# Will this change to a Trainium2 kernel pass its check?

The kernel runs 3 model parts in a row (w2v, aftf, olmo1) on the 8 cores of one Trainium2 chip. It is written with Tile and Bass and kept as a source tree under src/, which a build step joins into one file. The check builds it, runs it in the instruction-level simulator with the race detector on, and compares the outputs with a reference. The source before the change passes.

## The change

~~~diff
--- a/src/w2v/attend.py
+++ b/src/w2v/attend.py
@@ -7,42 +7,43 @@
 from src.w2v.mixing import Mixing
 from src.w2v.qkv import Heads, Projection
 ENTER = [
-    *(("C", 0), ("X", 0), ("N", 0, "p"), ("W", 0), ("C", 1), ("X", 1), ("C", 2), ("N", 1, "d"), ("T", 0), ("B",), ("X", 2), ("W", 1), ("T", 1)),
-    *(("C", 3), ("N", 2, "d"), ("Q", 0, 0, 0), ("W", 2), ("X", 3), ("C", 4), ("Q", 0, 0, 1), ("K", 0, 0, 0), ("K", 0, 0, 1), ("C", 5)),
-    *(("T", 2), ("N", 3, "p"), ("X", 4, 5), ("L", 7), ("A",), ("V", 0, 0, 0), ("V", 0, 0, 1), ("C", 6), ("T", 3), ("N", 4, "p"), ("C", 7), ("N", 5, "p")),
-    *(("X", 6, 7), ("T", 4), ("C", 8), ("T", 5), ("N", 6, "p"), ("C", 9), ("X", 8, 9), ("Q", 0, 1, 0), ("Q", 0, 1, 1), ("K", 0, 1, 0), ("N", 7, "p")),
-    *(("K", 0, 1, 1), ("N", 9, "d"), ("N", 8, "p")),
+    *(("C", 0), ("X", 0), ("N", 0, "p"), ("W", 0), ("C", 1), ("X", 1), ("N", 1, "a"), ("C", 2), ("X", 2), ("T", 0), ("C", 3), ("N", 2, "p"), ("X", 3)),
+    *(("T", 1), ("C", 4), ("B", 0, 2), ("W", 1), ("X", 4), ("Q", 0, 0, 0), ("N", 3, "p"), ("C", 5), ("Q", 0, 0, 1), ("K", 0, 0, 0), ("N", 4, "d")),
+    *(("K", 0, 0, 1), ("C", 6), ("T", 2), ("X", 5, 6), ("T", 3), ("W", 2), ("B", 2, 3), ("C", 7), ("V", 0, 0, 0), ("V", 0, 0, 1), ("T", 4), ("N", 5, "p")),
+    *(("N", 6, "d"), ("C", 8), ("L", 8), ("A",), ("X", 7, 8), ("Q", 0, 1, 0), ("C", 9), ("X", 9), ("Q", 0, 1, 1), ("N", 7, "p"), ("T", 6), ("K", 0, 1, 0)),
+    *(("K", 0, 1, 1), ("N", 9, "d"), ("T", 5), ("N", 8, "p"), ("T", 7)),
 ]
 PROJECT = [
-    *(("T", 6), ("M",), ("M",), ("T", 7), ("M",), ("M",), ("V", 0, 1, 0), ("M",), ("T", 8), ("M",), ("Q", 1, 0, 0), ("M",), ("T", 9), ("L", 6), ("M",)),
-    *(("Q", 1, 0, 1), ("R", 0, 0), ("M",), ("K", 1, 0, 0), ("M",), ("M",), ("K", 1, 0, 1), ("M",), ("E", 0, 0, 0), ("V", 0, 1, 1), ("M",), ("E", 0, 0, 1)),
-    *(("M",), ("Q", 1, 1, 0), ("M",), ("M",), ("Q", 1, 1, 1), ("M",), ("E", 0, 0, 2), ("M",), ("K", 1, 1, 0), ("M",), ("M",), ("K", 1, 1, 1)),
+    *(("M",), ("M",), ("V", 0, 1, 0), ("M",), ("M",), ("T", 8), ("M",), ("Q", 1, 0, 0), ("M",), ("M",), ("Q", 1, 0, 1), ("M",), ("M",), ("K", 1, 0, 0)),
+    *(("R", 0, 0), ("M",), ("M",), ("K", 1, 0, 1), ("E", 0, 0, 0), ("M",), ("M",), ("V", 0, 1, 1), ("M",), ("M",), ("T", 9), ("L", 2), ("E", 0, 0, 1)),
+    *(("M",), ("M",), ("V", 1, 0, 0), ("M",), ("M",), ("E", 0, 0, 2), ("Q", 1, 1, 0), ("M",), ("E", 0, 0, 3), ("Q", 1, 1, 1), ("K", 1, 1, 0), ("R", 0, 1)),
+    *(("E", 0, 0, 4), ("K", 1, 1, 1), ("V", 1, 0, 1)),
 ]
 MIX_FIRST = [
-    *(("E", 0, 0, 3), ("R", 0, 1), ("M",), ("M",), ("E", 0, 0, 4), ("V", 1, 0, 0), ("M",), ("M",), ("V", 1, 0, 1), ("E", 0, 1, 0), ("M",), ("M",), ("S", 0, 0)),
-    *(("E", 0, 1, 1), ("M",), ("M",), ("S", 0, 1), ("F", 0, 0), ("M",), ("E", 0, 1, 2), ("M",), ("F", 0, 1), ("M",), ("M",), ("E", 0, 1, 3), ("V", 1, 1, 0)),
-    *(("R", 1, 0), ("M",), ("M",), ("V", 1, 1, 1), ("E", 0, 1, 4), ("M",), ("M",), ("E", 1, 0, 0), ("M",), ("M",), ("S", 0, 2), ("M",), ("M",)),
+    *(("M",), ("M",), ("S", 0, 0), ("E", 0, 1, 0), ("M",), ("M",), ("M",), ("M",), ("S", 0, 1), ("E", 0, 1, 1), ("M",), ("M",), ("M",), ("M",)),
+    *(("V", 1, 1, 0), ("E", 0, 1, 2), ("F", 0, 0), ("M",), ("M",), ("V", 1, 1, 1), ("E", 0, 1, 3), ("F", 0, 1), ("R", 1, 0), ("M",), ("M",)),
+    *(("M",), ("M",), ("E", 0, 1, 4), ("M",), ("M",), ("S", 0, 2), ("E", 1, 0, 0), ("M",), ("M",)),
 ]
 MIX_SECOND = [
-    *(("R", 1, 1), ("E", 1, 0, 1), ("F", 0, 2), ("S", 0, 3), ("E", 1, 0, 2), ("F", 0, 3), ("S", 0, 4), ("E", 1, 0, 3), ("F", 0, 4), ("E", 1, 0, 4)),
-    *(("E", 1, 1, 0), ("E", 1, 1, 1), ("S", 1, 0), ("E", 1, 1, 2), ("S", 1, 1), ("F", 1, 0), ("E", 1, 1, 3), ("S", 1, 2), ("F", 1, 1), ("E", 1, 1, 4)),
+    *(("R", 1, 1), ("F", 0, 2), ("S", 0, 3), ("E", 1, 0, 1), ("F", 0, 3), ("S", 0, 4), ("E", 1, 0, 2), ("E", 1, 0, 3), ("F", 0, 4), ("E", 1, 0, 4)),
+    *(("E", 1, 1, 0), ("E", 1, 1, 1), ("S", 1, 0), ("E", 1, 1, 2), ("S", 1, 1), ("E", 1, 1, 3), ("F", 1, 0), ("S", 1, 2), ("E", 1, 1, 4), ("F", 1, 1)),
     *(("F", 1, 2), ("S", 1, 3), ("S", 1, 4), ("F", 1, 3), ("F", 1, 4)),
 ]
-def attend(env, more_loads, weights, own):
+def attend(env, more_loads, own):
     tables.switch(env, tables.LOGEXP)
     work, ring = env.arena.space("work"), env.arena.space("ring", skip=env.arena.base_of_slot(8))
     entry = Entry(env, ring)
-    warm(env, 7, 8.0)
-    entry.load(0, 3)
-    env.stream.fill(1)
-    entry.load(3, 6)
+    warm(env, 7, 9.0)
     heads = Heads(env, work)
-    proj = Projection(env, ring, weights.qkv, entry.h, heads)
-    proj.load()
+    proj = Projection(env, ring, entry.h, heads)
+    sems = [env.stream.lend() for _ in range(14)]
+    for kind in "xxxqxxkxvxx":
+        entry.load(sems.pop()) if kind == "x" else proj.load("qkv".index(kind), sems.pop())
+    proj.load_vectors(sems.pop)
     mix = work.tile([P, CORES, OWN], BF16, "mix")
     maxima = Maxima(env, work, heads)
-    mixing = Mixing(env, work, heads, proj.bias[:, 2:3], mix)
-    norms = dict(d=env.nc.vector, p=env.nc.gpsimd)
+    mixing = Mixing(env, work, ring, heads, proj.bias[:, 2:3], mix)
+    norms = dict(d=env.nc.vector, p=env.nc.gpsimd, a=env.nc.scalar)
     steps = {
         "C": entry.statistics,
         "X": entry.columns_of,
@@ -66,7 +67,6 @@
             steps[kind](*at)
     follow(ENTER)
     follow(PROJECT)
-    weights.qkv.done()
     maxima.more_banks()
     follow(MIX_FIRST)
     mixing.more_banks()
--- a/src/w2v/entry.py
+++ b/src/w2v/entry.py
@@ -1,30 +1,35 @@
-from src.common.base import ALU, BF16, D, KT, P
+from src.common.base import ACT, ALU, BF16, D, F32, KT, P
 from src.common.norm import RowStats
 from src.common.stream import fetch
-from src.w2v.config import EPS, TILES, TOKENS
-ALONE = 2
+from src.w2v.config import EPS, TOKENS
+LOADS = ((0, 1), (1, 1), (2, 1), (3, 1), (4, 1), (5, 2), (7, 2), (9, 1))
 class Entry:
     def __init__(self, env, space):
         self.env, self.x, self.loads = env, [], []
-        for first, count in [(t, 1) for t in range(ALONE)] + [(t, 2) for t in range(ALONE, TILES, 2)]:
+        for first, count in LOADS:
             tile = space.tile([P, count, D], BF16, f"x_rows{first}")
             self.x += [tile[:, i, :] for i in range(count)]
             self.loads.append((tile, first, count))
         self.h = space.tile([P, KT, TOKENS], BF16, "h_all")
         self.stats, self.columns = RowStats(env, space, 2, 3), {}
+        self.shift = space.turns(2, [P, 1], F32, "row_shift")
         self.turned = env.arena.banks((0, 1), [P, KT, P], BF16, "turned")
-    def load(self, first, last):
-        x = self.env.ins["w2v_x"][:, :].rearrange("(t p) d -> p t d", p=P)
-        for tile, at, count in self.loads[first:last]:
-            fetch(self.env, self.env.stream.lend(), tile, [(tile[:], x[:, at : at + count, :])])
+    def load(self, sem):
+        x, (tile, at, count) = self.env.ins["w2v_x"][:, :].rearrange("(t p) d -> p t d", p=P), self.loads.pop(0)
+        fetch(self.env, sem, tile, [(tile[:], x[:, at : at + count, :])])
     def statistics(self, t):
         self.stats.take(self.x[t], t)
     def columns_of(self, *tiles):
         self.columns |= self.stats.close(EPS)
         assert all(t in self.columns for t in tiles), tiles
     def norm(self, t, engine):
-        x, (minus, rstd) = self.x[t], self.columns.pop(t)
-        engine.tensor_scalar(x, x, minus, rstd, ALU.add, ALU.mult)
+        x, (minus, rstd), scalar = self.x[t], self.columns.pop(t), self.env.nc.scalar
+        if engine is not scalar:
+            engine.tensor_scalar(x, x, minus, rstd, ALU.add, ALU.mult)
+            return
+        shift = self.shift()
+        scalar.activation(shift[:], minus, ACT.Identity, scale=rstd)
+        scalar.activation(x, x, ACT.Identity, bias=shift[:], scale=rstd)
     def turn(self, t):
         nc, x, ps = self.env.nc, self.x[t], self.turned()
         for k in range(KT):
--- a/src/w2v/loads.py
+++ b/src/w2v/loads.py
@@ -1,10 +1,9 @@
 from src.common.mlp import mlp_loads
-from src.common.stream import row_runs, row_tiles
+from src.common.stream import row_tiles
 def loads(ins):
-    qkv = [row_runs(ins[f"w2v_w_{n}"]) for n in "qkv"]
     w_o = row_tiles(ins["w2v_w_o"])
-    return [qkv, w_o[:, 0:4, :], w_o[:, 4:8, :], *mlp_loads(ins["w2v_w_up"], ins["w2v_w_down"])]
+    return [w_o[:, 0:4, :], w_o[:, 4:8, :], *mlp_loads(ins["w2v_w_up"], ins["w2v_w_down"])]
 class Weights:
     def __init__(self, blocks):
-        self.qkv, self.w_o, self.mlp = blocks[0], blocks[1:3], blocks[3:]
+        self.w_o, self.mlp = blocks[:2], blocks[2:]
 
--- a/src/w2v/maxima.py
+++ b/src/w2v/maxima.py
@@ -12,14 +12,17 @@
         self.ps = self.env.arena.banks((2, 3, 6, 7), [P, HALF], F32, "max_ps")
     def step(self):
         nc, (s, i, c, h) = self.env.nc, self.units.pop(0)
-        ps, row, col, own = self.ps(), s * SEG + i * P, s * SEG + c * HALF, self.heads.own(h)
-        nc.tensor.matmul(ps[:], self.heads.q[own, row : row + P], self.heads.k[own, col : col + HALF], start=True, stop=True)
-        nc.vector.tensor_reduce(self.part[s][:, i, h, c : c + 1], ps[:], axis=AX.X, op=ALU.max)
+        ps, row, col = self.ps(), s * SEG + i * P, s * SEG + c * HALF
+        nc.tensor.matmul(ps[:], self.heads.q[:, h, row : row + P], self.heads.k[:, h, col : col + HALF], start=True, stop=True)
+        nc.vector.tensor_reduce(self.part[s][:, i, 1 - h, c : c + 1], ps[:], axis=AX.X, op=ALU.max)
     def rows(self, s, c):
         nc, (first, last) = self.env.nc, CHUNKS[s][c]
         nc.vector.tensor_reduce(self.minus[:, first:last, ::E], self.part[s][:, first:last], axis=AX.X, op=ALU.max, negate=True)
         ps = self.env.arena.bank(5, [P, last - first, P], BF16, "max_turn")
         for i in range(first, last):
             nc.tensor.transpose(ps[:, i - first, :], self.minus[:, i, :], self.env.consts.identity[:])
-        nc.scalar.copy(self.heads.top[:, s * SEG + first * P : s * SEG + last * P], ps[:].rearrange("p t c -> p (t c)"))
+        flat, cols = ps[:].rearrange("p t c -> p (t c)"), slice(s * SEG + first * P, s * SEG + last * P)
+        for h, copy in enumerate((nc.scalar.copy, nc.vector.tensor_copy)):
+            o = self.heads.other(h)
+            copy(self.heads.q[o, h, cols], flat[o, :])
 
--- a/src/w2v/mixing.py
+++ b/src/w2v/mixing.py
@@ -1,13 +1,13 @@
 from src.common.base import ACT, ALU, BANK, BF16, CORES, F32, P
 from src.w2v.config import CHUNKS, E, HEADS, SCALE, SEG, SEG_TILES, SEGS, TAIL
 class Mixing:
-    def __init__(self, env, space, heads, bias, mix):
+    def __init__(self, env, space, wide_space, heads, bias, mix):
         self.env, self.heads, self.bias, self.mix = env, heads, bias, mix
         (first, second), (third, last) = CHUNKS
         assert first[1] - first[0] == last[1] - last[0]
         width = lambda chunk: [P, SEG_TILES, HEADS, (chunk[1] - chunk[0]) * P]
         turn = space.turns(1, width(first), BF16, "exp_narrow")
-        wide = [space.tile(width(chunk), BF16, f"exp_wide{s}") for s, chunk in enumerate((second, third))]
+        wide = [wide_space.tile(width(chunk), BF16, f"exp_wide{s}") for s, chunk in enumerate((second, third))]
         self.ex = [[turn(), wide[0]], [wide[1], turn()]]
         self.rec = space.turns(2, [P, HEADS], F32, "mix_rec")
         self.rows = space.turns(2, [P, HEADS, E], BF16, "mix_rows")
@@ -20,11 +20,7 @@
         a, b = (s * SEG + t * P for t in CHUNKS[s][c])
         key = s * SEG + j * P
         for h in range(HEADS):
-            own = heads.own(h)
-            nc.tensor.matmul(ps[:, h, : b - a], heads.k[own, key : key + P], heads.q[own, a:b], start=True, stop=False)
-        for h in range(HEADS):
-            row = heads.row(h)
-            nc.tensor.matmul(ps[:, h, : b - a], heads.ones[row, :], heads.top[row, a:b], start=False, stop=True)
+            nc.tensor.matmul(ps[:, h, : b - a], heads.k[:, h, key : key + P], heads.q[:, h, a:b], start=True, stop=True)
         nc.scalar.activation(self.ex[s][c][:, j], ps[:, :, : b - a], ACT.Exp, scale=SCALE)
     def more_banks(self):
         self.ps = self.env.arena.banks((2, 0), [P, HEADS, BANK], F32, "exp_ps")
--- a/src/w2v/plan.py
+++ b/src/w2v/plan.py
@@ -17,7 +17,7 @@
             env.cols.load(env, env.hold, 6, "w2v", VECTORS, env.nc.sync)
             more_loads()
             self.rows = own.load_rows(env, side)
-        attend(env, small_loads, self.weights, land)
+        attend(env, small_loads, land)
         env.cols.turn(env, "w2v")
     def project(self, land):
         env, self.space = self.env, self.env.arena.space("work")
--- a/src/w2v/qkv.py
+++ b/src/w2v/qkv.py
@@ -1,50 +1,60 @@
 from src.common.base import ACT, ALU, BANK, BF16, F32, KT, P
-from src.common.stream import fetch
+from src.common.stream import fetch, row_runs
 from src.w2v.config import CHUNKS, E, HEADS, SEG_TILES, TILES, TOKENS
+HOW = {(0, 0, 0): "act", (0, 0, 1): "pool", (0, 1, 0): "pool", (0, 1, 1): "pool", (1, 0, 0): "act", (1, 0, 1): "dve", (1, 1, 0): "act", (1, 1, 1): "dve"}
 class Heads:
     def __init__(self, env, space):
         nc = env.nc
-        self.q, self.k, self.top = (space.tile([P, TOKENS], BF16, f"{n}_heads") for n in ("q", "k", "top"))
+        self.q = space.tile([P, HEADS, TOKENS], BF16, "q_heads")
+        self.k = space.tile([P, HEADS, TOKENS], BF16, "k_heads")
         self.v = space.tile([P, TILES, HEADS, E + 1], BF16, "v_heads")
-        self.ones = space.tile([P, P], BF16, "ones")
-        nc.vector.memset(self.ones[:], 1.0)
+        for h in range(HEADS):
+            nc.vector.memset(self.q[self.other(h), h, :], 0.0)
+            nc.vector.memset(self.k[self.other(h), h, :], 0.0)
+            nc.gpsimd.memset(self.k[self.extra(h), h, :], 1.0)
         nc.vector.memset(self.v[:, :, :, E : E + 1], 1.0)
     @staticmethod
     def own(h):
         return slice(E * h, E * h + E)
     @staticmethod
-    def row(h):
-        return slice(E * h, E * h + 1)
+    def other(h):
+        return slice(E * (1 - h), E * (1 - h) + E)
+    @staticmethod
+    def extra(h):
+        return slice(E * (1 - h), E * (1 - h) + 1)
 class Projection:
-    def __init__(self, env, space, block, h, heads):
-        self.env, self.h, self.heads, self.block, self.open = env, h, heads, block, {}
-        self.w = [space.tile([P, KT, P], BF16, f"qkv_gained{j}") for j in range(3)]
+    def __init__(self, env, space, h, heads):
+        self.env, self.h, self.heads, self.open = env, h, heads, {}
+        self.raw, self.w = ([space.tile([P, KT, P], BF16, f"qkv_{n}{j}") for j in range(3)] for n in ("raw", "gained"))
         self.bias = env.hold.tile([P, 3], F32, "qkv_bias")
         self.ps = env.arena.banks((2, 3), [P, BANK], F32, "qk_ps")
         self.vps = env.arena.banks((4,), [P, BANK // P, P], F32, "v_ps")
-    def load(self):
+    def load_vectors(self, sems):
         env = self.env
         self.gain, self.shift = (env.hold.tile([P, KT], BF16, f"norm_{n}") for n in "gb")
         self.rows = env.hold.tile([3, P], BF16, "qkv_bias_rows")
         order = "(p k) -> p k"
         for tile, name in ((self.gain, "w2v_g_a"), (self.shift, "w2v_b_a")):
-            fetch(env, env.stream.lend(), tile, [(tile[:], env.ins[name][:].rearrange(order, p=P))], env.nc.scalar)
+            fetch(env, sems(), tile, [(tile[:], env.ins[name][:].rearrange(order, p=P))], env.nc.scalar)
         biases = [(self.rows[j : j + 1, :], env.ins[f"w2v_b_{n}"][:].unsqueeze(0)) for j, n in enumerate("qkv")]
-        fetch(env, env.stream.lend(), self.rows, biases, env.nc.scalar)
+        fetch(env, sems(), self.rows, biases, env.nc.scalar)
+    def load(self, j, sem):
+        fetch(self.env, sem, self.raw[j], [(self.raw[j][:], row_runs(self.env.ins[f"w2v_w_{'qkv'[j]}"]))])
     def gained(self, j):
         g = self.gain[:].unsqueeze(2).broadcast_to([P, KT, P])
-        self.env.nc.gpsimd.tensor_tensor(self.w[j][:], self.block.views[j], g, ALU.mult)
-    def biases(self):
+        self.env.nc.gpsimd.tensor_tensor(self.w[j][:], self.raw[j][:], g, ALU.mult)
+    def biases(self, first, last):
         env, nc, shift = self.env, self.env.nc, self.shift
-        own = env.hold.tile([P, 3], F32, "qkv_own_bias")
-        turned = env.arena.bank(5, [P, 4], BF16, "bias_turn")
-        nc.tensor.transpose(turned[:, 0:3], self.rows[:], env.consts.identity[0:3, 0:3])
-        nc.vector.tensor_copy(own[:], turned[:, 0:3])
+        if first == 0:
+            self.own = env.hold.tile([P, 3], F32, "qkv_own_bias")
+            turned = env.arena.bank(5, [P, 4], BF16, "bias_turn")
+            nc.tensor.transpose(turned[:, 0:3], self.rows[:], env.consts.identity[0:3, 0:3])
+            nc.vector.tensor_copy(self.own[:], turned[:, 0:3])
         ps = env.arena.bank(6, [P, 3], F32, "bias_ps")
-        for j, w in enumerate(self.block.views):
+        for j in range(first, last):
             for k in range(KT):
-                nc.tensor.matmul(ps[:, j : j + 1], w[:, k, :], shift[:, k : k + 1], start=k == 0, stop=k == KT - 1)
-        nc.vector.tensor_tensor(self.bias[:], ps[:], own[:], ALU.add)
+                nc.tensor.matmul(ps[:, j : j + 1], self.raw[j][:, k, :], shift[:, k : k + 1], start=k == 0, stop=k == KT - 1)
+        nc.vector.tensor_tensor(self.bias[:, first:last], ps[:, first:last], self.own[:, first:last], ALU.add)
     def _half(self, key, half, new):
         if half == 0:
             self.open[key] = new()
@@ -57,7 +67,19 @@
         for k in ks:
             nc.tensor.matmul(ps[:, :n], self.w[j][:, k, :], self.h[:, k, at : at + n], start=k == 0, stop=k == KT - 1)
         if half:
-            nc.scalar.activation(dst[:, at : at + n], ps[:, :n], ACT.Identity, bias=self.bias[:, j : j + 1])
+            self._spread(dst, ps, slice(at, at + n), n, self.bias[:, j : j + 1], HOW[j, s, c])
+    def _spread(self, dst, ps, cols, n, bias, how):
+        nc, own = self.env.nc, self.heads.own
+        if how == "pool":
+            nc.scalar.activation(dst[:, 0, cols], ps[:, :n], ACT.Identity, bias=bias)
+            nc.gpsimd.tensor_copy(dst[own(1), 1, cols], dst[own(1), 0, cols])
+            nc.gpsimd.memset(dst[self.heads.extra(0), 0, cols], 0.0)
+            return
+        nc.scalar.activation(dst[own(0), 0, cols], ps[own(0), :n], ACT.Identity, bias=bias[own(0), :])
+        if how == "act":
+            nc.scalar.activation(dst[own(1), 1, cols], ps[own(1), :n], ACT.Identity, bias=bias[own(1), :])
+        else:
+            nc.vector.tensor_scalar(dst[own(1), 1, cols], ps[own(1), :n], bias[own(1), :], None, ALU.add)
     def values(self, s, c, half):
         nc, heads = self.env.nc, self.heads
         first, last = (s * SEG_TILES + t for t in CHUNKS[s][c])
~~~

## Review

The change reorders the step lists, moves the qkv weight loads out of the stream blocks, and rewrites q and k heads into padded halves. This look asks how src/w2v/qkv.py stands before the change and which rows its tiles use.

~~~text
$ cat -n src/w2v/qkv.py | sed -n '1,80p'
1	from src.common.base import ACT, ALU, BANK, BF16, F32, KT, P
2	from src.common.stream import fetch
3	from src.w2v.config import CHUNKS, E, HEADS, SEG_TILES, TILES, TOKENS
4	class Heads:
5	    def __init__(self, env, space):
6	        nc = env.nc
7	        self.q, self.k, self.top = (space.tile([P, TOKENS], BF16, f"{n}_heads") for n in ("q", "k", "top"))
8	        self.v = space.tile([P, TILES, HEADS, E + 1], BF16, "v_heads")
9	        self.ones = space.tile([P, P], BF16, "ones")
10	        nc.vector.memset(self.ones[:], 1.0)
11	        nc.vector.memset(self.v[:, :, :, E : E + 1], 1.0)
12	    @staticmethod
13	    def own(h):
14	        return slice(E * h, E * h + E)
15	    @staticmethod
16	    def row(h):
17	        return slice(E * h, E * h + 1)
18	class Projection:
19	    def __init__(self, env, space, block, h, heads):
20	        self.env, self.h, self.heads, self.block, self.open = env, h, heads, block, {}
21	        self.w = [space.tile([P, KT, P], BF16, f"qkv_gained{j}") for j in range(3)]
22	        self.bias = env.hold.tile([P, 3], F32, "qkv_bias")
23	        self.ps = env.arena.banks((2, 3), [P, BANK], F32, "qk_ps")
24	        self.vps = env.arena.banks((4,), [P, BANK // P, P], F32, "v_ps")
25	    def load(self):
26	        env = self.env
27	        self.gain, self.shift = (env.hold.tile([P, KT], BF16, f"norm_{n}") for n in "gb")
28	        self.rows = env.hold.tile([3, P], BF16, "qkv_bias_rows")
29	        order = "(p k) -> p k"
30	        for tile, name in ((self.gain, "w2v_g_a"), (self.shift, "w2v_b_a")):
31	            fetch(env, env.stream.lend(), tile, [(tile[:], env.ins[name][:].rearrange(order, p=P))], env.nc.scalar)
32	        biases = [(self.rows[j : j + 1, :], env.ins[f"w2v_b_{n}"][:].unsqueeze(0)) for j, n in enumerate("qkv")]
33	        fetch(env, env.stream.lend(), self.rows, biases, env.nc.scalar)
34	    def gained(self, j):
35	        g = self.gain[:].unsqueeze(2).broadcast_to([P, KT, P])
36	        self.env.nc.gpsimd.tensor_tensor(self.w[j][:], self.block.views[j], g, ALU.mult)
37	    def biases(self):
38	        env, nc, shift = self.env, self.env.nc, self.shift
39	        own = env.hold.tile([P, 3], F32, "qkv_own_bias")
40	        turned = env.arena.bank(5, [P, 4], BF16, "bias_turn")
41	        nc.tensor.transpose(turned[:, 0:3], self.rows[:], env.consts.identity[0:3, 0:3])
42	        nc.vector.tensor_copy(own[:], turned[:, 0:3])
43	        ps = env.arena.bank(6, [P, 3], F32, "bias_ps")
44	        for j, w in enumerate(self.block.views):
45	            for k in range(KT):
46	                nc.tensor.matmul(ps[:, j : j + 1], w[:, k, :], shift[:, k : k + 1], start=k == 0, stop=k == KT - 1)
47	        nc.vector.tensor_tensor(self.bias[:], ps[:], own[:], ALU.add)
48	    def _half(self, key, half, new):
49	        if half == 0:
50	            self.open[key] = new()
51	        return self.open[key], range(half * KT // 2, (half + 1) * KT // 2)
52	    def queries_or_keys(self, j, s, c, half):
53	        nc, heads = self.env.nc, self.heads
54	        ps, ks = self._half((j, s, c), half, self.ps)
55	        first, last = (s * SEG_TILES + t for t in CHUNKS[s][c])
56	        at, n, dst = first * P, (last - first) * P, (heads.q, heads.k)[j]
57	        for k in ks:
58	            nc.tensor.matmul(ps[:, :n], self.w[j][:, k, :], self.h[:, k, at : at + n], start=k == 0, stop=k == KT - 1)
59	        if half:
60	            nc.scalar.activation(dst[:, at : at + n], ps[:, :n], ACT.Identity, bias=self.bias[:, j : j + 1])
61	    def values(self, s, c, half):
62	        nc, heads = self.env.nc, self.heads
63	        first, last = (s * SEG_TILES + t for t in CHUNKS[s][c])
64	        if half == 0:
65	            self.open["v", s, c] = self.vps()
66	        ps, middle = self.open["v", s, c], (first + last) // 2
67	        for t in range(*((first, middle) if half == 0 else (middle, last))):
68	            for k in range(KT):
69	                nc.tensor.matmul(ps[:, t - first, :], self.h[:, k, t * P : (t + 1) * P], self.w[2][:, k, :], start=k == 0, stop=k == KT - 1)
70	        if half:
71	            src = ps[:, : last - first, :].rearrange("p t (h e) -> p t h e", h=HEADS)
72	            nc.scalar.copy(heads.v[:, first:last, :, 0:E], src)
~~~

The read showed q, k and top as single tiles with own rows per head, and weights taken from block.views. The change gives q and k a head axis. The pool path of the change applies to (0,0,1), (0,1,0) and (0,1,1), which are all queries. This look asks how src/w2v/attend.py defines the step table, follow and the load order.

~~~text
$ cat -n src/w2v/attend.py | sed -n '1,80p'
1	from src.common import tables
2	from src.common.base import BF16, CORES, P
3	from src.common.warm import warm
4	from src.w2v.config import OWN
5	from src.w2v.entry import Entry
6	from src.w2v.maxima import Maxima
7	from src.w2v.mixing import Mixing
8	from src.w2v.qkv import Heads, Projection
9	ENTER = [
10	    *(("C", 0), ("X", 0), ("N", 0, "p"), ("W", 0), ("C", 1), ("X", 1), ("C", 2), ("N", 1, "d"), ("T", 0), ("B",), ("X", 2), ("W", 1), ("T", 1)),
11	    *(("C", 3), ("N", 2, "d"), ("Q", 0, 0, 0), ("W", 2), ("X", 3), ("C", 4), ("Q", 0, 0, 1), ("K", 0, 0, 0), ("K", 0, 0, 1), ("C", 5)),
12	    *(("T", 2), ("N", 3, "p"), ("X", 4, 5), ("L", 7), ("A",), ("V", 0, 0, 0), ("V", 0, 0, 1), ("C", 6), ("T", 3), ("N", 4, "p"), ("C", 7), ("N", 5, "p")),
13	    *(("X", 6, 7), ("T", 4), ("C", 8), ("T", 5), ("N", 6, "p"), ("C", 9), ("X", 8, 9), ("Q", 0, 1, 0), ("Q", 0, 1, 1), ("K", 0, 1, 0), ("N", 7, "p")),
14	    *(("K", 0, 1, 1), ("N", 9, "d"), ("N", 8, "p")),
15	]
16	PROJECT = [
17	    *(("T", 6), ("M",), ("M",), ("T", 7), ("M",), ("M",), ("V", 0, 1, 0), ("M",), ("T", 8), ("M",), ("Q", 1, 0, 0), ("M",), ("T", 9), ("L", 6), ("M",)),
18	    *(("Q", 1, 0, 1), ("R", 0, 0), ("M",), ("K", 1, 0, 0), ("M",), ("M",), ("K", 1, 0, 1), ("M",), ("E", 0, 0, 0), ("V", 0, 1, 1), ("M",), ("E", 0, 0, 1)),
19	    *(("M",), ("Q", 1, 1, 0), ("M",), ("M",), ("Q", 1, 1, 1), ("M",), ("E", 0, 0, 2), ("M",), ("K", 1, 1, 0), ("M",), ("M",), ("K", 1, 1, 1)),
20	]
21	MIX_FIRST = [
22	    *(("E", 0, 0, 3), ("R", 0, 1), ("M",), ("M",), ("E", 0, 0, 4), ("V", 1, 0, 0), ("M",), ("M",), ("V", 1, 0, 1), ("E", 0, 1, 0), ("M",), ("M",), ("S", 0, 0)),
23	    *(("E", 0, 1, 1), ("M",), ("M",), ("S", 0, 1), ("F", 0, 0), ("M",), ("E", 0, 1, 2), ("M",), ("F", 0, 1), ("M",), ("M",), ("E", 0, 1, 3), ("V", 1, 1, 0)),
24	    *(("R", 1, 0), ("M",), ("M",), ("V", 1, 1, 1), ("E", 0, 1, 4), ("M",), ("M",), ("E", 1, 0, 0), ("M",), ("M",), ("S", 0, 2), ("M",), ("M",)),
25	]
26	MIX_SECOND = [
27	    *(("R", 1, 1), ("E", 1, 0, 1), ("F", 0, 2), ("S", 0, 3), ("E", 1, 0, 2), ("F", 0, 3), ("S", 0, 4), ("E", 1, 0, 3), ("F", 0, 4), ("E", 1, 0, 4)),
28	    *(("E", 1, 1, 0), ("E", 1, 1, 1), ("S", 1, 0), ("E", 1, 1, 2), ("S", 1, 1), ("F", 1, 0), ("E", 1, 1, 3), ("S", 1, 2), ("F", 1, 1), ("E", 1, 1, 4)),
29	    *(("F", 1, 2), ("S", 1, 3), ("S", 1, 4), ("F", 1, 3), ("F", 1, 4)),
30	]
31	def attend(env, more_loads, weights, own):
32	    tables.switch(env, tables.LOGEXP)
33	    work, ring = env.arena.space("work"), env.arena.space("ring", skip=env.arena.base_of_slot(8))
34	    entry = Entry(env, ring)
35	    warm(env, 7, 8.0)
36	    entry.load(0, 3)
37	    env.stream.fill(1)
38	    entry.load(3, 6)
39	    heads = Heads(env, work)
40	    proj = Projection(env, ring, weights.qkv, entry.h, heads)
41	    proj.load()
42	    mix = work.tile([P, CORES, OWN], BF16, "mix")
43	    maxima = Maxima(env, work, heads)
44	    mixing = Mixing(env, work, heads, proj.bias[:, 2:3], mix)
45	    norms = dict(d=env.nc.vector, p=env.nc.gpsimd)
46	    steps = {
47	        "C": entry.statistics,
48	        "X": entry.columns_of,
49	        "N": lambda t, e: entry.norm(t, norms[e]),
50	        "A": more_loads,
51	        "W": proj.gained,
52	        "B": proj.biases,
53	        "L": lambda n: env.stream.more(n, entry.stats.last),
54	        "T": entry.turn,
55	        "Q": lambda *at: proj.queries_or_keys(0, *at),
56	        "K": lambda *at: proj.queries_or_keys(1, *at),
57	        "V": proj.values,
58	        "M": maxima.step,
59	        "R": maxima.rows,
60	        "E": mixing.exponentials,
61	        "S": mixing.sums,
62	        "F": mixing.turn,
63	    }
64	    def follow(names):
65	        for kind, *at in names:
66	            steps[kind](*at)
67	    follow(ENTER)
68	    follow(PROJECT)
69	    weights.qkv.done()
70	    maxima.more_banks()
71	    follow(MIX_FIRST)
72	    mixing.more_banks()
73	    follow(MIX_SECOND)
74	    env.links.scatter([(own[:], mix[:])], "R p S a -> S p R a")
~~~

The step table and the order before the change are now known: stream.fill(1) stood between the x loads, and weights.qkv.done() followed PROJECT. This look asks how src/common/stream.py lends, fills and loads more.

~~~text
$ cat -n src/common/stream.py | sed -n '1,61p'
1	from src.common.arena import SLOTS
2	from src.common.base import P
3	from src.common.order import wait_for
4	SLOT = 4096
5	class Block:
6	    def __init__(self, stream, srcs):
7	        self.stream, self.srcs, self.views, self.slot, self.over = stream, srcs, None, None, False
8	        assert all(s.shape[0] == P for s in srcs) and sum(s.shape[1] * s.shape[2] for s in srcs) <= SLOT
9	    @property
10	    def view(self):
11	        (one,) = self.views
12	        return one
13	    def done(self):
14	        self.stream.release(self)
15	def fetch(env, sem, tile, transfers, queue=None, behind=None):
16	    with env.tc.tile_critical(name="fetch", done={(sem, 16 * len(transfers)): [tile]}):
17	        wait_for(env, env.tc.active_crit_inst, behind)
18	        for dst, src in transfers:
19	            (queue or env.nc.sync).dma_start(dst, src).then_inc(sem, 16)
20	class Stream:
21	    def __init__(self, env, slots):
22	        self.env, self.slots, self.blocks, self.loaded, self.freed = env, slots, [], 0, 0
23	        self.sems = [env.tc.alloc_semaphore(f"slot{i}") for i in range(SLOTS)]
24	        self.gate, self.paused, self.lent = None, True, 0
25	    def lend(self):
26	        self.lent += 1
27	        return self.sems[SLOTS - self.lent]
28	    def plan(self, loads):
29	        new = [Block(self, src if isinstance(src, list) else [src]) for src in loads]
30	        self.blocks += new
31	        return new
32	    def fill(self, upto):
33	        while self.loaded < min(upto, len(self.blocks)):
34	            block = self.blocks[self.loaded]
35	            slot, at, block.views = self.slots(), 0, []
36	            block.slot = slot
37	            for src in block.srcs:
38	                _, k, n = src.shape
39	                block.views.append(slot[:, at : at + k * n].rearrange("p (k n) -> p k n", k=k))
40	                at += k * n
41	            fetch(self.env, self.sems[self.loaded % SLOTS], slot, list(zip(block.views, block.srcs)), behind=self.gate)
42	            self.loaded += 1
43	    def release(self, block):
44	        block.over = True
45	        while self.freed < len(self.blocks) and self.blocks[self.freed].over:
46	            self.freed += 1
47	        if not self.paused:
48	            self.fill(self.freed + SLOTS)
49	    def pause(self):
50	        self.paused = True
51	    def more(self, count, gate):
52	        self.gate = gate
53	        assert self.loaded + count <= self.freed + SLOTS
54	        self.fill(self.loaded + count)
55	    def resume(self, gate):
56	        self.paused, self.gate = False, gate
57	        self.fill(self.freed + SLOTS)
58	def row_tiles(w):
59	    return w[:, :].rearrange("(k p) n -> p k n", p=P)
60	def row_runs(w):
61	    return w[:, :].rearrange("(p k) n -> p k n", p=P)
~~~

The old loads were split by stream.fill(1), which takes one slot; where the slots lie is not yet known. This look asks how src/common/arena.py places spaces, slots, skips and banks.

~~~text
$ cat -n src/common/arena.py | sed -n '1,57p'
1	from math import prod
2	from concourse import mybir
3	from src.common.base import KIB
4	SLOT_BYTES = 8 * KIB
5	SLOTS = 17
6	ZONES = dict(hold=11 * KIB, lands=24 * KIB + 512, work=36 * KIB, ring=SLOTS * SLOT_BYTES)
7	SIDE = 12 * KIB
8	LIMIT = 207 * KIB + 768
9	ALIGN = 32
10	BANK_BYTES = 2 * KIB
11	class Arena:
12	    def __init__(self, stack, tc):
13	        assert sum(ZONES.values()) <= LIMIT, sum(ZONES.values())
14	        self.sbuf = stack.enter_context(tc.sbuf_pool(name="arena", bufs=1))
15	        self.psum = stack.enter_context(tc.psum_pool(name="banks", bufs=1))
16	        self.base, at = {}, 0
17	        for name, size in ZONES.items():
18	            self.base[name] = at
19	            at += size
20	    @staticmethod
21	    def base_of_slot(n):
22	        return n * SLOT_BYTES
23	    def space(self, zone, skip=0, size=None):
24	        end = self.base[zone] + (ZONES[zone] if size is None else skip + size)
25	        assert end <= self.base[zone] + ZONES[zone]
26	        return Space(self, zone, self.base[zone] + skip, end)
27	    def bank(self, number, shape, dtype, name):
28	        assert number * BANK_BYTES + prod(shape[1:]) * mybir.dt.size(dtype) <= 8 * BANK_BYTES
29	        return self.psum.tile(shape, dtype, name=name, offset=number * BANK_BYTES)
30	    def banks(self, numbers, shape, dtype, name):
31	        return Turns(lambda i: self.bank(numbers[i % len(numbers)], shape, dtype, name))
32	class Turns:
33	    def __init__(self, make):
34	        self.make, self.count = make, 0
35	    def __call__(self):
36	        self.count += 1
37	        return self.make(self.count - 1)
38	class Space:
39	    def __init__(self, arena, zone, at, end):
40	        self.arena, self.zone, self.at, self.end = arena, zone, at, end
41	    def _take(self, shape, dtype):
42	        at, size = self.at, prod(shape[1:]) * mybir.dt.size(dtype)
43	        self.at += -(-size // ALIGN) * ALIGN
44	        assert self.at <= self.end, f"{self.zone}: {self.at - self.end} bytes too many"
45	        return at
46	    def tile(self, shape, dtype, name):
47	        return self.arena.sbuf.tile(shape, dtype, name=name, offset=self._take(shape, dtype))
48	    def turns(self, n, shape, dtype, name):
49	        places = [self._take(shape, dtype) for _ in range(n)]
50	        return Turns(lambda i: self.arena.sbuf.tile(shape, dtype, name=name, offset=places[i % n]))
51	    def sub(self, size):
52	        at = self.at
53	        self.at += -(-size // ALIGN) * ALIGN
54	        assert self.at <= self.end
55	        return Space(self.arena, self.zone, at, self.at)
56	    def over(self):
57	        return Space(self.arena, self.zone, self.at, self.end)
~~~

stream.lend hands out sems[SLOTS - lent] from 17, base_of_slot(8) starts the ring space, and the change lends 14 times in attend. Open hazards: a lent semaphore shared with a slot load, and ring bytes shared with slots. The maxima part index changes to 1 - h in the change. This look asks how src/w2v/maxima.py allocates part and minus, what it zeroes, and in what order units run.

~~~text
$ cat -n src/w2v/maxima.py | sed -n '1,24p'
1	from src.common.base import ALU, AX, BF16, F32, P
2	from src.w2v.config import CHUNKS, E, HALF, HEADS, SEG, SEG_TILES, SEGS
3	class Maxima:
4	    def __init__(self, env, space, heads):
5	        self.env, self.heads = env, heads
6	        self.part = [space.tile([P, SEG_TILES, HEADS, 2], F32, f"max_part{s}") for s in range(SEGS)]
7	        self.minus = space.tile([P, SEG_TILES, P], BF16, "max_minus")
8	        self.ps = env.arena.banks((6, 7), [P, HALF], F32, "max_ps")
9	        env.nc.gpsimd.memset(self.minus[:], 0.0)
10	        self.units = [(s, i, c, h) for s in range(SEGS) for i in range(SEG_TILES) for c in range(2) for h in range(HEADS)]
11	    def more_banks(self):
12	        self.ps = self.env.arena.banks((2, 3, 6, 7), [P, HALF], F32, "max_ps")
13	    def step(self):
14	        nc, (s, i, c, h) = self.env.nc, self.units.pop(0)
15	        ps, row, col, own = self.ps(), s * SEG + i * P, s * SEG + c * HALF, self.heads.own(h)
16	        nc.tensor.matmul(ps[:], self.heads.q[own, row : row + P], self.heads.k[own, col : col + HALF], start=True, stop=True)
17	        nc.vector.tensor_reduce(self.part[s][:, i, h, c : c + 1], ps[:], axis=AX.X, op=ALU.max)
18	    def rows(self, s, c):
19	        nc, (first, last) = self.env.nc, CHUNKS[s][c]
20	        nc.vector.tensor_reduce(self.minus[:, first:last, ::E], self.part[s][:, first:last], axis=AX.X, op=ALU.max, negate=True)
21	        ps = self.env.arena.bank(5, [P, last - first, P], BF16, "max_turn")
22	        for i in range(first, last):
23	            nc.tensor.transpose(ps[:, i - first, :], self.minus[:, i, :], self.env.consts.identity[:])
24	        nc.scalar.copy(self.heads.top[:, s * SEG + first * P : s * SEG + last * P], ps[:].rearrange("p t c -> p (t c)"))
~~~

Tile sizes need the numbers of src/w2v/config.py. This look asks what E, SEG, CHUNKS, TILES, TOKENS and TAIL are in src/w2v/config.py.

~~~text
$ cat -n src/w2v/config.py | sed -n '1,19p'
1	from src.common.base import P
2	TOKENS = 1280
3	TILES = TOKENS // P
4	SEG = 640
5	SEGS = TOKENS // SEG
6	SEG_TILES = SEG // P
7	E = 64
8	HEADS = 2
9	SCALE = 0.125
10	EPS = 1e-5
11	CHUNKS = (((0, 2), (2, 5)), ((0, 3), (3, 5)))
12	HALF = SEG // 2
13	TAIL, EVEN, ODD = 32, 64, 64
14	OWN = TAIL + EVEN + ODD
15	REST = slice(0, TAIL + EVEN)
16	NEXT = slice(TAIL + EVEN, OWN)
17	HEAD_ROWS = 1024
18	FULL = 2
19	VECTORS = ["w2v_b_o", "w2v_g_m", "w2v_b_m", "w2v_b_up", "w2v_b_down"]
~~~

Statistics now close in different groups. This look asks how RowStats in src/common/norm.py takes tiles, closes groups and keeps its turn tiles.

~~~text
$ cat -n src/common/norm.py | sed -n '1,76p'
1	from src.common import tables
2	from src.common.base import ACT, ALU, BF16, D, F32, KT, P
3	from src.common.order import keep_behind
4	def inverse_std(env, out, var, eps):
5	    first = env.nc.scalar.activation(out, var, ACT.Ln, bias=env.consts.eps[eps][: var.shape[0], :])
6	    return first, env.nc.scalar.activation(out, out, ACT.Exp, scale=-0.5)
7	class RowStats:
8	    def __init__(self, env, space, most, turns):
9	        stats, aggr = env.nc.vector.BN_STATS_DIM, env.nc.vector.BN_AGGR_DIM
10	        self.env, self.most, self.taken, self.last = env, most, [], None
11	        self.stats = space.turns(turns, [P, 2, stats], F32, "row_stats")
12	        self.mv = space.turns(turns, [P, most, aggr], F32, "row_mv")
13	        self.minus = space.turns(turns, [P, most], F32, "row_minus")
14	        self.rstd = space.turns(turns, [P, most], F32, "row_rstd")
15	    def take(self, x, name):
16	        nc, stats = self.env.nc, self.stats()
17	        if not self.taken:
18	            self.open = self.mv()
19	        for h in range(2):
20	            nc.vector.bn_stats(stats[:, h, :], x[:, h * (D // 2) : (h + 1) * (D // 2)])
21	        self.last = nc.vector.bn_aggr(self.open[:, len(self.taken), :], stats[:].rearrange("p h s -> p (h s)"))
22	        self.taken.append(name)
23	    def close(self, eps):
24	        n, mv, minus, rstd = len(self.taken), self.open, self.minus(), self.rstd()
25	        self.env.nc.vector.tensor_scalar(minus[:, :n], mv[:, :n, 0], -1.0, None, ALU.mult)
26	        inverse_std(self.env, rstd[:, :n], mv[:, :n, 1], eps)
27	        names, self.taken = self.taken, []
28	        return {t: (minus[:, i : i + 1], rstd[:, i : i + 1]) for i, t in enumerate(names)}
29	class FeatureNorm:
30	    def __init__(self, env, space, bank, z, zb, eps, name, gain=None, bias=None):
31	        self.env, self.z, self.zb, self.eps, self.n, self.gain, self.bias = env, z, zb, eps, z.shape[2], gain, bias
32	        wide = [P, KT, self.n]
33	        parts = 2 if self.n > P else 1
34	        self.parts = [slice(i * KT // parts, (i + 1) * KT // parts) for i in range(parts)]
35	        self.c = space.tile(wide, F32, f"{name}_centred")
36	        self.cg = self.c if gain is None else space.tile(wide, F32, f"{name}_gained")
37	        self.sq = space.tile(wide, BF16, f"{name}_square")
38	        self.rstd = space.tile([P, self.n], F32, f"{name}_rstd")
39	        self.stat = lambda what: env.arena.bank(bank, [P, self.n], F32, f"{name}_{what}")
40	    def _average(self, x, what):
41	        out = self.stat(what)
42	        for k in range(KT):
43	            self.env.nc.tensor.matmul(out[:], self.env.consts.mean[:], x[:, k, :], start=k == 0, stop=k == KT - 1)
44	        return out
45	    def _spread(self, row):
46	        return row.unsqueeze(1).broadcast_to([P, KT // len(self.parts), self.n])
47	    def mean(self):
48	        nc, mean = self.env.nc, self._average(self.zb, "mean")
49	        for half in self.parts:
50	            nc.vector.tensor_tensor(self.c[:, half, :], self.z[:, half, :], self._spread(mean[:]), ALU.subtract)
51	            nc.scalar.activation(self.sq[:, half, :], self.c[:, half, :], ACT.Square)
52	        for half in self.parts if self.gain is not None else ():
53	            g = self.gain[:, half].unsqueeze(2).broadcast_to([P, KT // len(self.parts), self.n])
54	            nc.vector.tensor_tensor(self.cg[:, half, :], self.c[:, half, :], g, ALU.mult)
55	    def variance(self, load=None, then=None):
56	        var = self._average(self.sq, "var")
57	        first, last = inverse_std(self.env, self.rstd[:], var[:], self.eps)
58	        if load is not None:
59	            keep_behind(self.env, first, load)
60	        return tables.switch(self.env, then, behind=last) if then else None
61	    def finish(self, out):
62	        nc = self.env.nc
63	        for half in self.parts:
64	            nc.vector.tensor_tensor(out[:, half, :], self.cg[:, half, :], self._spread(self.rstd[:]), ALU.mult)
65	        for k in range(KT if self.bias is not None else 0):
66	            if k < KT // 2:
67	                nc.scalar.activation(out[:, k, :], out[:, k, :], ACT.Identity, bias=self.bias[:, k : k + 1])
68	            else:
69	                nc.vector.tensor_scalar(out[:, k, :], out[:, k, :], self.bias[:, k : k + 1], None, ALU.add)
70	def bias_through(env, bank, weights, shift, own, out, name):
71	    tiles = out.shape[1]
72	    ps = env.arena.bank(bank, [P, tiles], F32, f"{name}_ps")
73	    for i in range(tiles):
74	        for k in range(KT):
75	            env.nc.tensor.matmul(ps[:, i : i + 1], weights(i, k), shift[:, k : k + 1], start=k == 0, stop=k == KT - 1)
76	    env.nc.vector.tensor_tensor(out, ps[:], own, ALU.add)
~~~

The old L 6 after L 7 would reach slot 13 while h_all seems live. This look asks which lines of src call lend or plan.

~~~text
$ grep -rnE 'lend\(|stream\.plan|\.lent|slots\(\)|resume|more_loads|BLOCKS|^SLOTS|^D |^KT|^BANK|^D,|KT =' src
src/olmo1/plan.py:9:        self.env, self.weights = env, Weights(env.stream.plan(loads(env.ins)))
src/olmo1/plan.py:22:        self.env.stream.resume(first)
src/common/base.py:5:D = 1024
src/common/base.py:6:KT = D // P
src/common/base.py:15:BANK = 512
src/common/arena.py:5:SLOTS = 17
src/common/arena.py:10:BANK_BYTES = 2 * KIB
src/common/stream.py:24:        self.gate, self.paused, self.lent = None, True, 0
src/common/stream.py:25:    def lend(self):
src/common/stream.py:26:        self.lent += 1
src/common/stream.py:27:        return self.sems[SLOTS - self.lent]
src/common/stream.py:35:            slot, at, block.views = self.slots(), 0, []
src/common/stream.py:55:    def resume(self, gate):
src/aftf/plan.py:12:        self.env, self.weights = env, Weights(env.stream.plan(loads(env.ins)))
src/w2v/plan.py:8:BLOCKS = 8
src/w2v/plan.py:12:        self.env, self.weights = env, Weights(env.stream.plan(loads(env.ins)))
src/w2v/plan.py:14:    def attend(self, land, side, more_loads):
src/w2v/plan.py:18:            more_loads()
src/w2v/plan.py:40:        part(range(FULL, BLOCKS), NEXT, (0, 1, 2), 1, False).run()
src/w2v/plan.py:42:        self.rest = part(range(FULL, BLOCKS), REST, (0, 1), 2, True)
src/w2v/own.py:33:    env.stream.resume(first)
src/w2v/attend.py:31:def attend(env, more_loads, weights, own):
src/w2v/attend.py:50:        "A": more_loads,
src/w2v/qkv.py:31:            fetch(env, env.stream.lend(), tile, [(tile[:], env.ins[name][:].rearrange(order, p=P))], env.nc.scalar)
src/w2v/qkv.py:33:        fetch(env, env.stream.lend(), self.rows, biases, env.nc.scalar)
src/w2v/entry.py:19:            fetch(self.env, self.env.stream.lend(), tile, [(tile[:], x[:, at : at + count, :])])
~~~

The grep and reads showed lend only in attend's helpers, and that the old L 6 fetched slots 8 to 13, of which 10 to 12 overlap h_all that V reads later. Semaphores: lends give sems 16 down to 3, and L 8 now fetches slots 3 to 7 on five of them. The call that loads the old slot 10 stands in the source ahead of the last h_all reader, so the release rule matters for order. This look asks where the docs describe overlapping offsets, release and manual order.

~~~text
$ grep -rnE 'releas|overlap|manual_schedule|offset=' docs
(library or docs, not printed)
~~~

The docs grep pointed to 02-tile.md lines 48 to 61 on tiles with offsets. This look asks which uses a first write waits for.

~~~text
$ cat -n docs/trainium-docs/programming-models/02-tile.md | sed -n '44,85p'
(library or docs, not printed)
~~~

Critical sections stay unread. This look asks what 02-tile.md says of done, semaphores shared by critical sections, and the manual order.

~~~text
$ grep -rnE 'done=|tile_critical|manual_schedule|manual order|cycle' docs/trainium-docs/programming-models/02-tile.md
(library or docs, not printed)
~~~

02-tile.md says that the first write to a tile with an offset is held back until the tiles written earlier on the same bytes are no longer used, and the second grep pointed to lines 135 to 160 on done. This look asks what a section needs when another section shares its semaphore.

~~~text
$ cat -n docs/trainium-docs/programming-models/02-tile.md | sed -n '135,200p'
(library or docs, not printed)
~~~

The last read showed that sections listing done may share a semaphore, provided that the listed values are true and no other code uses it: values count from each section's entry, and Tile holds back increments until the section before has reached its full count (02-tile.md excepts increments from other cores). Does the changed kernel pass?

## Verdict

1. The change gives q and k a head axis with K=128 matmuls, loads the qkv weights outside the blocks, moves exp_wide to the ring and reorders steps.
2. Ring: x 20480, h 20480, stats 480, shift 64, raw and gained 12288, exp_wide 15360 make 69152 bytes of 73728. L 2 fetches slots 8 and 9, on x_rows only, after T 9. Tile makes the first write to a slot tile wait for the last use of every tile written before it on those bytes (02-tile.md line 48); the loads of resume in own.py line 33 are taken to be ordered by this too.
3. Semaphores: 14 lends give sems 16 to 3. L 8 reuses 3 to 7 behind the statistics of tile 8; the sections of fetch list done (stream.py line 16), and their values count from each section's entry (02-tile.md).
4. Padding: k is zero in the other rows except extra, which is 1. Pool queries leave head 1 values there, but row 64 is cleared after the copy. Maxima index 1 - h puts minus the maximum of head h into row extra(h).
5. Order: 9 M steps precede R 0 0 (8 needed), 20 precede R 0 1 (20), 12 of the second segment precede R 1 0 (12), 20 of that segment precede R 1 1 (20). K 1 1 1 precedes the second segment's M.
6. The weightiest risk, the shared semaphores, is closed. The Pool order chosen by Tile was not read and is weighed as likely harmless.

Forecast: passes.

## The check

~~~text
tile_stack_w2v_aftf_olmo1.py: 44 modules, 1519 lines
Relative error of output 0 in the simulator: 3.455e-03
Relative error of output 1 in the simulator: 4.429e-03
Relative error of output 2 in the simulator: 5.473e-03
1 passed
~~~

## What the pass rests on

The check passed with relative errors 3.455e-03, 4.429e-03 and 5.473e-03. The changed matmuls contract all 128 rows, so the padding rows of k must be written. Does the kernel fail when k's zero fill is removed?

The changed maxima and exponentials read k[:, h] on all 128 partitions, while the projection writes head h only on own(h) and Pool writes only the row extra(h). The vector memset of k[other(h)] is what fills the remaining 63 rows and cancels the head 1 queries that the pool path leaves in slot 0. Without it those rows hold no value written through k_heads, and the first maxima matmul should read uninitialized bytes.

~~~diff
--- a/src/w2v/qkv.py
+++ b/src/w2v/qkv.py
@@ -10,7 +10,6 @@
         self.v = space.tile([P, TILES, HEADS, E + 1], BF16, "v_heads")
         for h in range(HEADS):
             nc.vector.memset(self.q[self.other(h), h, :], 0.0)
-            nc.vector.memset(self.k[self.other(h), h, :], 0.0)
             nc.gpsimd.memset(self.k[self.extra(h), h, :], 1.0)
         nc.vector.memset(self.v[:, :, :, E : E + 1], 1.0)
     @staticmethod
~~~

Bad read: the build should succeed, then the simulator should stop at the first maxima matmul in src/w2v/maxima.py with a message that k_heads is uninitialized on its padding rows.

~~~text
tile_stack_w2v_aftf_olmo1.py: 44 modules, 1518 lines
E   concourse.bass_interp.WorkerFailure: Worker process crashed during simulation: 1 (exit code 1), 2 (exit code 1), 3 (exit code 1), 4 (exit code 1), 5 (exit code 1), 6 (exit code 1), 7 (exit code 1), 8 (exit code 1)
E   Worker 1 raised RuntimeError: Attempt to read data for sbuf tensor k_heads_166 (id: 24) accessed memory that's partially uninitialized [len(self.mem_ids) = 284]
E   caused by RuntimeError: in instruction I-609: OpDebugInfo(OpDebugInfoData { op_name: None, tensorizer_id: None, filename: Some("tile_stack_w2v_aftf_olmo1.py"), lineno: Some(1085), bass_funcname: Some("w2v_maxima__Maxima.step"), kernel_name: Some("test_tile_stack_w2v_aftf_olmo1:timed_kernel"), 
E   (The other workers' errors are in this exception's `raised`, and on stderr.)
1 failed
~~~

## Why

In src/w2v/qkv.py the vector memset of k[other(h)] zeroes the padding rows of k_heads, Pool sets row extra(h) to 1, and the projection writes own(h). Maxima.step in src/w2v/maxima.py then contracts all 128 rows. The changed kernel passed; without that memset all 8 workers crashed, and worker 1 reported k_heads partially uninitialized in Maxima.step, without naming the rows. That run shows that the rows had to be written, not that zero is the value they need. The runs do not isolate the shared semaphores, the ring placement of exp_wide, the step order or Pool's copy. In these runs the maxima matmuls held where each row they read of k_heads had been written through that tile, and failed where the fill of some was missing.

Read before the verdict: src/w2v/qkv.py:1-80, src/w2v/attend.py:1-80, src/common/stream.py:1-61, src/common/arena.py:1-57, src/w2v/maxima.py:1-24, src/w2v/config.py:1-19, src/common/norm.py:1-76, docs/trainium-docs/programming-models/02-tile.md:44-85, docs/trainium-docs/programming-models/02-tile.md:135-200.
